# Will this change to a Trainium2 kernel pass its check?

The kernel runs 3 model parts in a row (fnetl, yuan, dsdec) on the 8 cores of one Trainium2 chip. It is written with Tile and Bass and kept as a source tree under src/, which a build step joins into one file. The check builds it, runs it in the instruction-level simulator with the race detector on, and compares the outputs with a reference. The source before the change passes.

## The change

~~~diff
--- a/src/common/constants.py
+++ b/src/common/constants.py
@@ -1,5 +1,6 @@
 import numpy as np
 from concourse import bass, mybir
+from src.common import warm
 from src.common.stream import Load
 COPY = mybir.ActivationFunctionType.Copy
 IDENT, TURN_Y, CAUSAL, TURN_D, BLOCKS, WIDTH = 0, 128, 256, 376, 440, 444
@@ -42,6 +43,7 @@
 def identities(kit):
     nc, dve, pool, a = kit.nc, kit.dve, kit.pool, kit.arena
     dve.hold(nc.gpsimd, dve.tick(nc.vector.memset(a["ONES_B"][:], 1.0)))
+    dve.hold(nc.tensor, warm.start(kit))
     nc.vector.memset(a["EPS"][:], 1e-6)
     for out in (a["CB"][:, :128], a["IDF"][:]):
         ins = nc.gpsimd.affine_select(out, a["ONES_B"][:], [[-1, 128]], mybir.AluOpType.is_equal, 0.0, channel_multiplier=1)
--- a/src/common/plan.py
+++ b/src/common/plan.py
@@ -24,6 +24,7 @@
 PLACES = {
     "CB": ("K", 0, (128, 444), bf),
     "ONES_B": ("K", 1280, (128, 128), bf),
+    "ZEROS": ("K", 4960, (128, 256), bf),
     "IDF": ("K", 1536, (128, 128), f32),
     "VECB": ("K", 2048, (128, 108), bf),
     "YGA": ("K", 2272, (128, 16), f32),
@@ -84,7 +85,7 @@
     "WO": ("B", 24576, (128, 2, 2048), bf),
     "WDN": ("C", 0, (128, 6, 2048), bf),
     "ZR": ("W12", 0, (128, 8, 40), bf),
-    "LNZ": ("K", 4960, (128, 80), f32),
+    "LNZ": ("K", 5472, (128, 80), f32),
     "RATEZ": ("W9", 0, (128, 8, 40), f32),
     "CRS": ("W1", 0, (128, 2, 320), f32),
     "GZ": ("C", 2560, (128, 8, 320), bf),
--- /dev/null
+++ b/src/common/warm.py
@@ -0,0 +1,8 @@
+def start(kit):
+    return kit.dve.tick(kit.nc.vector.memset(kit.arena["ZEROS"][:], 0.0))
+def fill(kit, bank, count):
+    a, out = kit.arena, kit.arena.bank(bank, 256)
+    for _ in range(count):
+        ins = kit.nc.tensor.matmul(out, a["ONES_B"][:], a["ZEROS"][:], start=True, stop=True)
+    return kit.pe.tick(ins)
+
--- a/src/dsdec/stage_out.py
+++ b/src/dsdec/stage_out.py
@@ -4,6 +4,7 @@
 def run(kit):
     nc, a, pe, act, dve = kit.nc, kit.arena, kit.pe, kit.act, kit.dve
     with kit.section("dsdec_out") as s:
+        kit.stream.feed(until="WD3:0", after=(kit.pool, kit.pool.tick(nc.gpsimd.nop())))
         turned = a.bank(2, 2 * KC * B, dtype=mybir.dt.bfloat16).rearrange("p (h k t) -> p h k t", h=2, k=KC)
         for head in range(2):
             for k in range(KC):
--- a/src/fnetl/dft.py
+++ b/src/fnetl/dft.py
@@ -1,5 +1,5 @@
 from concourse import mybir
-from src.common import constants
+from src.common import constants, warm
 from src.common.layout import cols
 from src.fnetl.config import KD, KP, KT, ROWS
 CT_BANKS = ((0, range(3)), (1, range(3, KT)))
@@ -26,6 +26,7 @@
 def partial_sums(kit, s, identity):
     nc, a, pe, act, dve, hold = kit.nc, kit.arena, kit.pe, kit.act, kit.dve, kit.stream.hold
     pt = a["PT"]
+    warm.fill(kit, P_BANKS[0], 18)
     kit.pool.hold(nc.tensor, identity)
     turned = turned_rows(kit)
     for i in range(KT):
--- a/src/fnetl/stage_ffn.py
+++ b/src/fnetl/stage_ffn.py
@@ -1,5 +1,5 @@
 from concourse import mybir
-from src.common import constants, evacuate, norm
+from src.common import constants, evacuate, norm, warm
 from src.common.constants import vec
 from src.common.layout import cols
 from src.fnetl.config import EVEN, HALF, KD, KF, ODD, ROWS, part_of
@@ -103,11 +103,12 @@
     a, pe, act, dve = kit.arena, kit.pe, kit.act, kit.dve
     with kit.section("fnetl_even_down") as s:
         down(kit, s, EVEN, EVEN_BANKS, made=AHEAD)
+        warm.fill(kit, EVEN_BANKS[0], 5)
         kit.stream.feed(until="LAT2", after=(pe, 1))
         s.ends_all(pe, act, dve)
         FoldHalves(kit, ("WQ", range(FIRST_FOLDS, KD))).steps(KD)
         s.last()
-        s.ends(pe, *a.get("H1", "WD1"))
+        s.ends(pe, *a.get("H1", "WD1", "ZEROS", "ONES_B"))
         s.ends(act, *a.get("WQ", "FOLD", "YGA"))
         s.ends(dve, *a.get("YGA", "WQ", "FOLD"))
 
--- a/src/fnetl/stage_rows.py
+++ b/src/fnetl/stage_rows.py
@@ -17,9 +17,9 @@
         dft.partial_sums(kit, s, constants.identities(kit))
         s.last()
         s.ends(kit.pool, *a.get("CB", "IDF", "ONES_B"))
-        s.ends(kit.pe, *a.get("CB", "CT", "CTT", "X", "XH", "IMW", "CD", "SD", "PT"))
+        s.ends(kit.pe, *a.get("ZEROS", "ONES_B", "CB", "CT", "CTT", "X", "XH", "IMW", "CD", "SD", "PT"))
         s.ends(kit.act, *a.get("CTT", "PT"))
-        s.ends(kit.dve, *a.get("CB", "ONES_B", "EPS", "MASKS", "IMW", "CTT", "PT"))
+        s.ends(kit.dve, *a.get("CB", "ONES_B", "ZEROS", "EPS", "MASKS", "IMW", "CTT", "PT"))
         s.ends_all(kit.pe, kit.act, kit.dve)
 def run(kit):
     nc, a, pe, act, dve, pool = kit.nc, kit.arena, kit.pe, kit.act, kit.dve, kit.pool
--- a/src/yuan/attend.py
+++ b/src/yuan/attend.py
@@ -79,6 +79,7 @@
     nc, a, pe, act, dve = kit.nc, kit.arena, kit.pe, kit.act, kit.dve
     p, heads = Projection(kit), [Head(kit, 0), Head(kit, 1)]
     folds = FoldHalves(kit, ("WV", range(KZ)))
+    p.blocks(s)
     for j in range(4):
         p.raw(j)
     s.ends(pe, *a.get("GZ", "WK", "WQ"))
@@ -98,12 +99,12 @@
     p.turn(2)
     folds.steps(2)
     p.turn_leaves(2, act)
-    p.blocks(s)
     act.hold(nc.tensor, p.turned[1][1])
     dve.hold(nc.tensor, p.products[2])
     heads[0].score()
     p.turn(3)
-    dve.hold(nc.tensor, p.by_block)
+    kit.pool.hold(nc.tensor, p.by_block)
+    dve.hold(nc.tensor, folds.added[-1])
     act.hold(nc.tensor, p.rates_out)
     p.values(0)
     heads[0].maxima()
--- a/src/yuan/project.py
+++ b/src/yuan/project.py
@@ -15,8 +15,8 @@
     def blocks(self, s):
         kit, a = self.kit, self.kit.arena
         by_block = a["GZC"][:].rearrange("p k (r t) -> p k r t", r=8)
-        self.by_block = kit.dve.tick(kit.nc.vector.tensor_copy(by_block, self.z.rearrange("p r k t -> p k r t")))
-        s.ends(kit.dve, *a.get("GZ", "GZC"))
+        self.by_block = kit.pool.tick(kit.nc.gpsimd.tensor_copy(by_block, self.z.rearrange("p r k t -> p k r t")))
+        s.ends(kit.pool, *a.get("GZ", "GZC"))
     def raw(self, j):
         name, head = ORDER[j]
         out = self.kit.arena.bank(RAW[j], T)
--- a/src/yuan/stage_finish.py
+++ b/src/yuan/stage_finish.py
@@ -18,13 +18,13 @@
         for part in range(2):
             bank = a.bank(BANKS[part], 320).rearrange("p (m t) -> p m t", m=KZ)
             n = dve.tick(nc.vector.tensor_tensor(y[:, :, :, part], bank, a["X2"][:, KZ * part : KZ * part + KZ, :], ADD))
+        kit.stream.feed(until="WD3:5", after=(dve, n), window=2)
         dve.hold(nc.tensor, n)
         rows = a.bank(2, 1024, rows=2 * ROWS, dtype=mybir.dt.bfloat16)
         for j in range(KZ):
             both = y[:, j].rearrange("p t h -> p (t h)")
             ins = nc.tensor.transpose(rows[:, 128 * j : 128 * j + 128], both, a["CB"][:, :128])
         pe.hold(nc.scalar, pe.tick(ins))
-        kit.stream.feed(until="WD3:5", after=(pe, pe.n), window=2)
         act.tick(nc.scalar.copy(a["Y1R"][:], rows))
         s.ends(act, a["Y1R"])
         s.last()
~~~

## Review

The diff adds warm matmuls, a ZEROS tile at K offset 4960, a gpsimd copy in Projection.blocks and earlier stream.feed calls. This listing is to find out which files make up src and where the arena, queue, stream and section code lies.

~~~text
$ wc -l src/*
     1 src/NAME
   206 src/build.py
    33 src/common/arena.py
    67 src/common/constants.py
    27 src/common/evacuate.py
    81 src/common/exchange.py
    15 src/common/fold.py
    20 src/common/kit.py
    14 src/common/layout.py
    13 src/common/lines.py
    53 src/common/norm.py
   169 src/common/plan.py
    33 src/common/section.py
    60 src/common/stream.py
    24 src/dsdec/config.py
    29 src/dsdec/loads.py
    42 src/dsdec/new_token.py
   124 src/dsdec/stage_attend.py
    56 src/dsdec/stage_cache.py
    82 src/dsdec/stage_ffn.py
    31 src/dsdec/stage_finish.py
    34 src/dsdec/stage_out.py
   109 src/dsdec/stage_queries.py
    23 src/fnetl/config.py
    84 src/fnetl/dft.py
    17 src/fnetl/loads.py
   112 src/fnetl/stage_ffn.py
    59 src/fnetl/stage_norm.py
    40 src/fnetl/stage_rows.py
     5 src/main.py
   112 src/schedule.py
   143 src/yuan/attend.py
    20 src/yuan/config.py
    23 src/yuan/enter.py
    19 src/yuan/loads.py
    36 src/yuan/prepare.py
    79 src/yuan/project.py
    23 src/yuan/stage_attention.py
    92 src/yuan/stage_ffn.py
    33 src/yuan/stage_finish.py
    36 src/yuan/stage_norm.py
  2279 total
~~~

The listing gave src/common/plan.py as the placement file, with arena.py, section.py, kit.py, lines.py and stream.py beside it. This read asks which tiles lie in region K near 4960 to 5792, and what sizes the regions have.

~~~text
$ cat -n src/common/plan.py | sed -n '1,80p'
1	from concourse import mybir
2	bf, f32 = mybir.dt.bfloat16, mybir.dt.float32
3	REGIONS = {
4	    "K": 7552,
5	    "A": 44032,
6	    "B": 32768,
7	    "C": 24576,
8	    "D": 16384,
9	    "F": 27648,
10	    "H": 12288,
11	    "OUT": 10240,
12	    "IN": 10240,
13	    "W1": 2560,
14	    "W2": 6144,
15	    "W6": 4864,
16	    "W7": 1280,
17	    "W8": 1280,
18	    "W9": 1664,
19	    "W11": 4096,
20	    "W12": 768,
21	    "W13": 1920,
22	    "W14": 2304,
23	}
24	PLACES = {
25	    "CB": ("K", 0, (128, 444), bf),
26	    "ONES_B": ("K", 1280, (128, 128), bf),
27	    "IDF": ("K", 1536, (128, 128), f32),
28	    "VECB": ("K", 2048, (128, 108), bf),
29	    "YGA": ("K", 2272, (128, 16), f32),
30	    "EPS": ("K", 2336, (128, 1), f32),
31	    "TURN3": ("K", 2368, (128, 2), bf),
32	    "COS2": ("K", 2400, (128, 320), bf),
33	    "SIN2": ("K", 3040, (128, 320), bf),
34	    "M3": ("K", 3680, (128, 128), bf),
35	    "STAT": ("K", 4064, (128, 64), f32),
36	    "LNR": ("K", 4320, (128, 160), f32),
37	    "GCR": ("K", 4960, (3, 512), bf),
38	    "QP": ("K", 5984, (128, 5, 3, 32), bf),
39	    "IMW": ("K", 6944, (128, 2, 128), bf),
40	    "MASKS": ("K", 7488, (128, 3), f32),
41	    "X": ("A", 0, (128, 5, 512), bf),
42	    "CD": ("A", 5120, (128, 4, 1024), bf),
43	    "SD": ("A", 13312, (128, 4, 1024), bf),
44	    "CT": ("A", 21504, (80, 2, 2, 640), bf),
45	    "X1R": ("C", 0, (128, 2, 8, 40), f32),
46	    "CTT": ("A", 26624, (128, 5, 320), bf),
47	    "PT": ("A", 29824, (128, 4, 2, 160), bf),
48	    "XH": ("A", 32384, (80, 2, 512), bf),
49	    "PS": ("A", 34432, (128, 2, 8, 80), bf),
50	    "PX": ("W8", 0, (128, 8, 80), bf),
51	    "TABF": ("C", 8768, (128, 316), f32),
52	    "VECR": ("C", 10816, (128, 128), bf),
53	    "CSN": ("C", 11584, (80, 2, 4, 64), bf),
54	    "Y0R": ("W11", 2048, (128, 1024), bf),
55	    "H1": ("C", 12800, (128, 4, 640), bf),
56	    "WU1": ("D", 0, (128, 8, 512), bf),
57	    "WD1": ("D", 8192, (128, 4, 1024), bf),
58	    "FOLD": ("H", 0, (128, 4, 256), bf),
59	    "VS": ("W1", 0, (128, 8, 80), f32),
60	    "CV": ("W2", 0, (128, 8, 80), f32),
61	    "SQ": ("W2", 2560, (128, 8, 80), bf),
62	    "X1B0": ("W2", 3840, (128, 8, 40), bf),
63	    "X1B1": ("W2", 4480, (128, 8, 40), bf),
64	    "VB": ("W7", 0, (128, 8, 80), bf),
65	    "Y0T": ("W8", 0, (128, 8, 80), bf),
66	    "SUME": ("C", 17920, (128, 8, 320), bf),
67	    "CVE": ("C", 7680, (128, 8, 40), f32),
68	    "SQE": ("C", 8960, (128, 8, 40), bf),
69	    "VBE": ("C", 9600, (128, 8, 40), bf),
70	    "VSE": ("C", 10240, (128, 8, 40), f32),
71	    "SUM0": ("H", 2048, (128, 8, 320), bf),
72	    "SUM1": ("H", 7168, (128, 8, 320), bf),
73	    "OUT0": ("OUT", 0, (128, 8, 320), bf),
74	    "OUT1": ("OUT", 5120, (128, 8, 320), bf),
75	    "IN0": ("IN", 0, (128, 8, 320), bf),
76	    "IN1": ("IN", 5120, (128, 8, 320), bf),
77	    "GATE0": ("A", 0, (128, 8, 688), bf),
78	    "UP0": ("A", 11008, (128, 8, 688), bf),
79	    "GATE1": ("A", 22016, (128, 8, 688), bf),
80	    "UP1": ("A", 33024, (128, 8, 688), bf),
~~~

GCR stands at K 4960 with 512 bf16 per row on 3 partitions, so 4960 to 5984, and ZEROS and the moved LNZ both share bytes with it only in partitions 0 to 2. This read asks what Section.ends and ends_all register.

~~~text
$ cat -n src/common/section.py | sed -n '1,33p'
1	class Section:
2	    def __init__(self, kit, name):
3	        self.kit, self.done = kit, {}
4	        self.guard = kit.tc.tile_critical(name=name, done=self.done)
5	    def __enter__(self):
6	        for line in self.kit.lines:
7	            line.n = 0
8	        self.kit.arena.touched.clear()
9	        self.kit.arena.used.clear()
10	        self.kit.stream.enter(self)
11	        self.guard.__enter__()
12	        return self
13	    def ends(self, line, *tensors):
14	        self.at(line.sem, line.n, tensors)
15	    def ends_all(self, *lines):
16	        for line in lines:
17	            self.ends(line, *(self.kit.arena.banks[i] for i in sorted(self.kit.arena.touched)))
18	    def at(self, sem, value, tensors):
19	        self.done.setdefault((sem, value), []).extend(t[:] for t in tensors)
20	    def last(self):
21	        for line in self.kit.lines:
22	            if line.n:
23	                line.chain()
24	                line.tick(line.engine.nop())
25	                self.at(line.sem, line.n, ())
26	    def __exit__(self, *exc):
27	        self.kit.stream.close()
28	        listed = {t.name for tensors in self.done.values() for t in tensors}
29	        missing = {name for name in self.kit.arena.used if self.kit.arena.placed[name].name not in listed}
30	        assert exc[0] or not missing, f"done= leaves out {sorted(missing)}: the section would drain"
31	        for line in self.kit.lines:
32	            assert exc[0] or not line.n or (line.sem, line.n) in self.done, "last() is missing"
33	        return self.guard.__exit__(*exc)
~~~

The even half of the feed-forward stage gets five warm matmuls on EVEN_BANKS[0] after down. This read asks whether a reader of that bank is ordered before them.

~~~text
$ cat -n src/fnetl/stage_ffn.py | sed -n '1,80p'
1	from concourse import mybir
2	from src.common import constants, evacuate, norm
3	from src.common.constants import vec
4	from src.common.layout import cols
5	from src.fnetl.config import EVEN, HALF, KD, KF, ODD, ROWS, part_of
6	from src.yuan.prepare import FoldHalves
7	GELU, ALU = mybir.ActivationFunctionType.Gelu_apprx_tanh, mybir.AluOpType
8	ALL = 8 * HALF
9	BIAS_BANK = 7
10	EVEN_BANKS, AHEAD = (5, 6, 7, 0, 1, 2, 3, 4), 6
11	FIRST_FOLDS = 4
12	def residual(kit):
13	    nc, a, dve, pool = kit.nc, kit.arena, kit.dve, kit.pool
14	    both = a["STAT"][:, 0:KD]
15	    dve.hold(nc.gpsimd, dve.tick(nc.vector.tensor_tensor(both, vec(kit, "fnetl_b_a0"), vec(kit, "fnetl_b_m0down"), ALU.add)))
16	    for part in (ODD, EVEN):
17	        x, rate = a["X1R"][:, part], part_of(a["LNR"][:, 80 : 80 + ROWS], part)
18	        pool.tick(nc.gpsimd.tensor_tensor(x, part_of(a["CV"][:], part), norm.over(rate, KD), ALU.mult))
19	        pool.chain()
20	        pool.tick(nc.gpsimd.tensor_tensor(x, x, norm.along(both, HALF), ALU.add))
21	def bias_of(kit):
22	    return kit.arena["STAT"][:, KD : KD + KF]
23	def hidden_bias(kit):
24	    nc, a, pe, dve = kit.nc, kit.arena, kit.pe, kit.dve
25	    column, sums = vec(kit, "fnetl_b_a0"), a.bank(BIAS_BANK, KF)
26	    for m in range(KF):
27	        for k in range(KD):
28	            ins = nc.tensor.matmul(sums[:, m : m + 1], a["WU1"][:, k, cols(m)], column[:, k : k + 1], start=k == 0, stop=k == KD - 1)
29	    pe.hold(nc.vector, pe.tick(ins))
30	    return dve.tick(nc.vector.tensor_tensor(bias_of(kit), sums, vec(kit, "fnetl_b_m0up"), ALU.add))
31	def up(kit, part, banks, meanwhile=None):
32	    nc, a, pe, act = kit.nc, kit.arena, kit.pe, kit.act
33	    got, out = a[f"IN{part}"][:].rearrange("p r (k t) -> p r k t", k=KD), a["H1"][:, :, ALL * part : ALL * part + ALL]
34	    filled = []
35	    for m in range(KF):
36	        for k in range(KD):
37	            ins = nc.tensor.matmul(a.bank(banks[m], ALL), a["WU1"][:, k, cols(m)], got[:, :, k, :], start=k == 0, stop=k == KD - 1)
38	            if m == k == 0:
39	                pe.tick(ins)
40	        full = pe.tick(ins)
41	        if meanwhile:
42	            meanwhile(m)
43	        pe.hold(nc.scalar, full)
44	        filled.append(act.tick(nc.scalar.activation(out[:, m, :], a.bank(banks[m], ALL), GELU, bias=bias_of(kit)[:, m : m + 1])))
45	    return filled
46	def down_products(kit, part, blocks, outs, filled=None):
47	    nc, a = kit.nc, kit.arena
48	    hidden = a["H1"][:, :, ALL * part : ALL * part + ALL]
49	    for i, ks in enumerate((range(KF // 2), range(KF // 2, KF))):
50	        done = []
51	        if filled and blocks[0] == 0:
52	            kit.stream.hold(nc.tensor, f"WD1:{i}")
53	        for m, out in zip(blocks, outs):
54	            for k in ks:
55	                if filled and m == 0:
56	                    kit.act.hold(nc.tensor, filled[k])
57	                ins = nc.tensor.matmul(out, a["WD1"][:, k, cols(m)], hidden[:, k, :], start=k == 0, stop=k == KF - 1)
58	            done.append(ins)
59	    return done
60	def down(kit, s, part, banks, filled=None, made=0, meanwhile=None):
61	    def product(blocks, outs):
62	        return down_products(kit, part, blocks, outs, filled)
63	    evacuate.by_receiver(kit, s, KD, banks, product, per_part=KD, tokens=HALF, part=part, made=made, after_pair=meanwhile)
64	def odd(kit):
65	    nc, a, pe, act, dve, pool = kit.nc, kit.arena, kit.pe, kit.act, kit.dve, kit.pool
66	    with kit.section("fnetl_ffn") as s:
67	        residual(kit)
68	        s.ends(pool, a["X1R"])
69	        bias_done = hidden_bias(kit)
70	        constants.cast_tables_rest(kit)
71	        s.ends(dve, *a.get("TABF", "CB"))
72	        nc.scalar.preload_act_table(GELU)
73	        kit.stream.feed(until="CSN", after=(pe, 2))
74	        pe.hold(nc.gpsimd, 2)
75	        pool.chain()
76	        pool.tick(nc.gpsimd.nop())
77	        dve.hold(nc.tensor, bias_done)
78	        filled = up(kit, ODD, (0, 1, 2, 3))
79	        down(kit, s, ODD, (4, 5, 6, 7, 0, 1, 2, 3), filled)
80	        s.ends_all(pe, act, dve)
~~~

The partial_sums routine gets 18 warm matmuls on P_BANKS[0] ahead of the pool hold. This read asks who writes and reads that bank later, and whether a literal pe count is used.

~~~text
$ cat -n src/fnetl/dft.py | sed -n '1,80p'
1	from concourse import mybir
2	from src.common import constants
3	from src.common.layout import cols
4	from src.fnetl.config import KD, KP, KT, ROWS
5	CT_BANKS = ((0, range(3)), (1, range(3, KT)))
6	P_BANKS = (2, 3, 4, 5)
7	V_BANKS = (6, 7, 0, 1)
8	W_BANKS = (2, 3)
9	PAIR = 2 * ROWS
10	def turned_rows(kit):
11	    nc, a, pe, done = kit.nc, kit.arena, kit.pe, []
12	    kit.stream.hold(nc.tensor, "CT")
13	    for bank, blocks in CT_BANKS:
14	        turned, at = a.bank(bank, 2 * PAIR * len(blocks), dtype=mybir.dt.bfloat16), 0
15	        for i in blocks:
16	            for c in range(2):
17	                for w in range(2):
18	                    ins = nc.tensor.transpose(turned[:, at : at + ROWS], a["CT"][:, c, w, cols(i)], a["CB"][:ROWS, :ROWS])
19	                    at += ROWS
20	        line, engine, copy = (kit.act, nc.scalar, nc.scalar.copy) if bank else (kit.dve, nc.vector, nc.vector.tensor_copy)
21	        pe.hold(engine, pe.tick(ins))
22	        done.append((line, line.tick(copy(a["CTT"][:, blocks.start : blocks.stop, :].rearrange("p i n -> p (i n)"), turned))))
23	    return done
24	def pair_of(kit, bank):
25	    return kit.arena.bank(bank, 2 * PAIR).rearrange("p (w m t) -> p w m t", w=2, m=2)
26	def partial_sums(kit, s, identity):
27	    nc, a, pe, act, dve, hold = kit.nc, kit.arena, kit.pe, kit.act, kit.dve, kit.stream.hold
28	    pt = a["PT"]
29	    kit.pool.hold(nc.tensor, identity)
30	    turned = turned_rows(kit)
31	    for i in range(KT):
32	        if i % 2 == 0:
33	            hold(nc.tensor, f"X{i}")
34	        for (line, count), (_, blocks) in zip(turned, CT_BANKS):
35	            if i == blocks.start:
36	                line.hold(nc.tensor, count)
37	        for m in range(KP):
38	            ins = nc.tensor.matmul(a.bank(P_BANKS[m], 2 * PAIR), a["X"][:, i, cols(m)], a["CTT"][:, i, :], start=i == 0, stop=i == KT - 1)
39	            if i == KT - 1:
40	                pe.tick(ins)
41	    ready = []
42	    for m in range(KP):
43	        both = a.bank(P_BANKS[m], 2 * PAIR).rearrange("p (c n) -> p c n", c=2)
44	        line, copy, scaled = (act, nc.scalar.copy, nc.scalar.mul) if m % 2 else (dve, nc.vector.tensor_copy, nc.vector.tensor_scalar_mul)
45	        pe.hold(line.engine, pe.n - KP + 1 + m)
46	        copy(pt[:, m, 0, :], both[:, 0, :])
47	        ready.append((line, line.tick(scaled(pt[:, m, 1, :], both[:, 1, :], -1.0))))
48	    masked = constants.masked_identities(kit, identity)
49	    for k in range(KP):
50	        if k == KP - 1:
51	            hold(nc.tensor, "XH")
52	            dve.hold(nc.tensor, masked)
53	            for m in range(KP):
54	                for w in range(2):
55	                    out, x, ones = pair_of(kit, V_BANKS[m])[:, w], a["XH"][:, w, cols(m)], a["IMW"][:ROWS, :, :ROWS]
56	                    nc.tensor.matmul(out, x, ones, start=False, stop=False, skip_group_check=True)
57	        line, count = ready[k]
58	        line.hold(nc.tensor, count)
59	        for c, place in enumerate(("CD", "SD")):
60	            if k % 2 == 0:
61	                hold(nc.tensor, f"{place}{k}")
62	            last = k == KP - 1 and c == 1
63	            for m in range(KD):
64	                ins = nc.tensor.matmul(
65	                    pair_of(kit, V_BANKS[m % KP])[:, :, m // KP, :], a[place][:, k, cols(m)], pt[:, k, c, :],
66	                    start=k == c == 0 and m < KP, stop=last, skip_group_check=True,
67	                )
68	                if last and m >= KP:
69	                    line, copy = (dve, nc.vector.tensor_copy) if m % 2 else (act, nc.scalar.copy)
70	                    pe.hold(line.engine, pe.tick(ins))
71	                    line.tick(copy(a["PS"][:, :, m % KP :: KP, :], pair_of(kit, V_BANKS[m % KP])))
72	    s.ends(act, a["PS"])
73	    s.ends(dve, a["PS"])
74	def whole_sums(kit, s, meanwhile):
75	    nc, a, pe = kit.nc, kit.arena, kit.pe
76	    banks = [a.bank(bank, 4 * ROWS) for bank in W_BANKS]
77	    half = lambda ap, h: ap[:, 4 * h : 4 * h + 4, :].rearrange("p m t -> p (m t)")
78	    for h, bank in enumerate(banks):
79	        for w in range(2):
80	            nc.tensor.matmul(bank, a["IMW"][:, w, :], half(a["PS"][:, w], h), start=w == 0, stop=False)
~~~

The change moves blocks to the head of the attention section and swaps its wait to the pool line, with a new wait on folds.added[-1]. This read asks which orders on PE the dve wait on by_block carried beyond GZC.

~~~text
$ cat -n src/yuan/attend.py | sed -n '60,139p'
60	                at, cols = STARTS[j] + first - TT[j][0], TT[j][1]
61	                block = a["P"][:rows, self.head, i, TT[j][0] : TT[j][0] + cols]
62	                ins = nc.tensor.transpose(flat[:cols, at : at + rows], block, a["CB"][:rows, :rows])
63	        return kit.pe.tick(ins)
64	    def turned_leave(self, full, line, engine):
65	        kit, a = self.kit, self.kit.arena
66	        copy = kit.nc.scalar.copy if line is kit.act else kit.nc.vector.tensor_copy
67	        flat = a.bank(TURNED[self.head], 600, dtype=mybir.dt.bfloat16)
68	        kit.pe.hold(engine, full)
69	        for j, (first, rows) in enumerate(TT):
70	            ins = copy(a["PTT"][:rows, self.head, j, : T - first], flat[:rows, STARTS[j] : STARTS[j] + T - first])
71	        return line.tick(ins)
72	    def mix(self):
73	        a, out = self.kit.arena, self.kit.arena.bank(MIXED[self.head], T)
74	        for j, (first, rows) in enumerate(TT):
75	            v = a["V"][:rows, j, 128 * self.head : 128 * self.head + 128]
76	            ins = self.kit.nc.tensor.matmul(out[:, first:], v, a["PTT"][:rows, self.head, j, : T - first], start=j == 0, stop=j == 2)
77	        return self.kit.pe.tick(ins)
78	def run(kit, s, output):
79	    nc, a, pe, act, dve = kit.nc, kit.arena, kit.pe, kit.act, kit.dve
80	    p, heads = Projection(kit), [Head(kit, 0), Head(kit, 1)]
81	    folds = FoldHalves(kit, ("WV", range(KZ)))
82	    for j in range(4):
83	        p.raw(j)
84	    s.ends(pe, *a.get("GZ", "WK", "WQ"))
85	    p.scale_tables()
86	    p.product(0)
87	    p.product(1)
88	    folds.steps(2)
89	    p.product(2)
90	    folds.steps(2)
91	    p.product(3)
92	    folds.steps(2)
93	    p.turn(0)
94	    p.turn(1)
95	    p.turn_leaves(0, act)
96	    p.turn_leaves(1, act)
97	    p.rates(4)
98	    p.turn(2)
99	    folds.steps(2)
100	    p.turn_leaves(2, act)
101	    p.blocks(s)
102	    act.hold(nc.tensor, p.turned[1][1])
103	    dve.hold(nc.tensor, p.products[2])
104	    heads[0].score()
105	    p.turn(3)
106	    dve.hold(nc.tensor, p.by_block)
107	    act.hold(nc.tensor, p.rates_out)
108	    p.values(0)
109	    heads[0].maxima()
110	    p.values_leave(0, act)
111	    p.turn_leaves(3, dve)
112	    heads[0].exponentials()
113	    act.hold(nc.tensor, p.values_out[0][1])
114	    p.values(1)
115	    p.values_leave(1, act)
116	    act.hold(nc.tensor, p.turned[2][1])
117	    dve.hold(nc.tensor, p.turned[3][1])
118	    heads[1].score()
119	    heads[1].maxima()
120	    heads[1].exponentials()
121	    p.values(2)
122	    s.ends(pe, *a.get("GZC", "WV"))
123	    heads[0].normalise()
124	    p.values_leave(2, dve)
125	    act.hold(nc.tensor, heads[0].raised[0])
126	    full = heads[0].turn()
127	    turned = heads[0].turned_leave(full, act, nc.scalar)
128	    heads[1].normalise()
129	    for line, count in p.values_out:
130	        line.hold(nc.tensor, count)
131	    act.hold(nc.tensor, turned)
132	    mixed = heads[0].mix()
133	    full = heads[1].turn()
134	    turned = heads[1].turned_leave(full, dve, nc.vector)
135	    pe.hold(nc.scalar, mixed)
136	    act.hold(nc.tensor, act.tick(nc.scalar.copy(a["MIX"][:, 0, :], a.bank(MIXED[0], T))))
137	    for m in range(AHEAD // 2):
138	        output(0, m)
139	    dve.hold(nc.tensor, turned)
~~~

Projection holds by_block, turned and products. This read asks which engine writes and reads each projection bank and tile and which waits guard them.

~~~text
$ cat -n src/yuan/project.py | sed -n '1,79p'
1	from concourse import mybir
2	from src.common.constants import TURN_Y
3	from src.yuan.config import KZ, SCALE, T, TT
4	MULT = mybir.AluOpType.mult
5	ORDER = (("WK", 0), ("WQ", 0), ("WK", 1), ("WQ", 1))
6	RAW, TURNED = (0, 1, 2, 3), (6, 7, 6, 7)
7	VALUES = ((4, 0), (4, 256), (7, 0))
8	class Projection:
9	    def __init__(self, kit):
10	        self.kit, a = kit, kit.arena
11	        self.z = a["GZ"][:].rearrange("p r (k t) -> p r k t", k=KZ)
12	        self.full, self.products, self.turns, self.turned, self.values_full, self.values_out = [], [], [], [], [], []
13	        self.rate = a["RATEZ"][:].rearrange("p r t -> p (r t)")
14	        self.column = a["STAT"][:, 56:59]
15	    def blocks(self, s):
16	        kit, a = self.kit, self.kit.arena
17	        by_block = a["GZC"][:].rearrange("p k (r t) -> p k r t", r=8)
18	        self.by_block = kit.dve.tick(kit.nc.vector.tensor_copy(by_block, self.z.rearrange("p r k t -> p k r t")))
19	        s.ends(kit.dve, *a.get("GZ", "GZC"))
20	    def raw(self, j):
21	        name, head = ORDER[j]
22	        out = self.kit.arena.bank(RAW[j], T)
23	        for k in range(KZ):
24	            w = self.kit.arena[name][:, k, 128 * head : 128 * head + 128]
25	            ins = self.kit.nc.tensor.matmul(out, w, self.z[:, :, k, :], start=k == 0, stop=k == KZ - 1)
26	        self.full.append(self.kit.pe.tick(ins))
27	    def scale_tables(self):
28	        for c, table in enumerate(self.kit.arena.get("COS2", "SIN2")):
29	            ins = self.kit.nc.vector.tensor_tensor(self.kit.arena["CRS"][:, c, :], table[:], self.rate, MULT)
30	        self.kit.dve.tick(ins)
31	        self.kit.dve.chain()
32	    def product(self, j):
33	        kit, nc, a = self.kit, self.kit.nc, self.kit.arena
34	        kit.pe.hold(nc.vector, self.full[j])
35	        for c in range(2):
36	            ins = nc.vector.tensor_tensor(a[f"AB{j // 2}"][:, j % 2, c, :], a.bank(RAW[j], T), a["CRS"][:, c, :], MULT)
37	        self.products.append(kit.dve.tick(ins))
38	    def rates(self, bank):
39	        kit, nc = self.kit, self.kit.nc
40	        out = kit.arena.bank(bank, len(TT))
41	        for i, (first, count) in enumerate(TT):
42	            ins = nc.tensor.matmul(out[:count, i : i + 1], self.rate[:1, first : first + count], kit.arena["IDF"][:1, :1], start=True, stop=True)
43	        kit.pe.hold(nc.scalar, kit.pe.tick(ins))
44	        nc.scalar.copy(self.column[:120, 0:2], out[:120, 0:2])
45	        self.rates_out = kit.act.tick(nc.scalar.copy(self.column[:80, 2:3], out[:80, 2:3]))
46	    def turn(self, j):
47	        kit, nc, a = self.kit, self.kit.nc, self.kit.arena
48	        if j >= 2:
49	            line, count = self.turned[j - 2]
50	            line.hold(nc.tensor, count)
51	        kit.dve.hold(nc.tensor, self.products[j])
52	        out, ab = a.bank(TURNED[j], T), a[f"AB{j // 2}"][:, j % 2]
53	        nc.tensor.matmul(out, a["CB"][:, :128], ab[:, 0, :], start=True, stop=False)
54	        ins = nc.tensor.matmul(out, a["CB"][:, TURN_Y : TURN_Y + 128], ab[:, 1, :], start=False, stop=True)
55	        self.turns.append(kit.pe.tick(ins))
56	    def turn_leaves(self, j, line):
57	        kit, nc = self.kit, self.kit.nc
58	        out, scale = kit.arena.bank(TURNED[j], T), SCALE if ORDER[j][0] == "WQ" else 1.0
59	        kit.pe.hold(line.engine, self.turns[j])
60	        scaled = nc.scalar.mul if line is kit.act else nc.vector.tensor_scalar_mul
61	        self.turned.append((line, line.tick(scaled(kit.arena["QK"][:, j, :], out, scale))))
62	    def values(self, i):
63	        kit, (first, count), (bank, at) = self.kit, TT[i], VALUES[i]
64	        out = kit.arena.bank(bank, 256, rows=count, at=at)
65	        for k in range(KZ):
66	            z = kit.arena["GZC"][:, k, first : first + count]
67	            ins = kit.nc.tensor.matmul(out, z, kit.arena["WV"][:, k, :], start=k == 0, stop=k == KZ - 1)
68	        self.values_full.append(kit.pe.tick(ins))
69	    def values_leave(self, i, line):
70	        kit, nc, count, (bank, at) = self.kit, self.kit.nc, TT[i][1], VALUES[i]
71	        kit.pe.hold(line.engine, self.values_full[i])
72	        kit.act.hold(line.engine, self.rates_out)
73	        scaled = nc.scalar.mul if line is kit.act else nc.vector.tensor_scalar_mul
74	        ins = scaled(kit.arena["V"][:count, i, :], kit.arena.bank(bank, 256, rows=count, at=at), self.column[:count, i : i + 1])
75	        self.values_out.append((line, line.tick(ins)))
76	def keys(kit, head):
77	    return kit.arena["QK"][:, ORDER.index(("WK", head)), :]
78	def queries(kit, head):
79	    return kit.arena["QK"][:, ORDER.index(("WQ", head)), :]
~~~

The down routine hands EVEN_BANKS to evacuate.by_receiver with six blocks made ahead; EVEN_BANKS[0] is bank 5. This read asks which engine reads bank 5 and whether PE waits for it before the new fill.

~~~text
$ cat -n src/common/evacuate.py | sed -n '1,27p'
1	from src.common import fold
2	def by_receiver(kit, s, blocks, banks, product, *, per_part, tokens, part=0, made=0, after_pair=None, after_part=None):
3	    nc, a, pe = kit.nc, kit.arena, kit.pe
4	    left = []
5	    for first in range(0, blocks, 2):
6	        pair, outs = (first, first + 1), []
7	        for m in pair:
8	            if m >= len(banks):
9	                line, count = left[m - len(banks)]
10	                line.hold(nc.tensor, count)
11	            outs.append(a.bank(banks[m % len(banks)], 8 * tokens))
12	        full = [pe.tick(ins) for ins in product(pair, outs)] if first >= made else [0, 0]
13	        for m, out, count in zip(pair, outs, full):
14	            line, engine = (kit.dve, nc.vector) if m % 2 else (kit.act, nc.scalar)
15	            copy = nc.vector.tensor_copy if m % 2 else nc.scalar.copy
16	            if count:
17	                pe.hold(engine, count)
18	            to = fold.part_view(kit, part + m // per_part, per_part)
19	            left.append((line, line.tick(copy(to[:, :, m % per_part, :], out.rearrange("p (s t) -> p s t", s=8)))))
20	        if after_pair:
21	            after_pair(first)
22	        if first % per_part == per_part - 2:
23	            whole = part + first // per_part
24	            s.ends(kit.act, a[f"OUT{whole}"])
25	            s.ends(kit.dve, a[f"OUT{whole}"])
26	            if after_part:
27	                after_part(whole)
~~~

Evacuation reads bank 5 on ACT at block 0, and PE holds only for block numbers of at least eight, so those lines show no PE wait before the fill. This read asks how even_up and even_down order PE, act and dve.

~~~text
$ cat -n src/fnetl/stage_ffn.py | sed -n '80,112p'
80	        s.ends_all(pe, act, dve)
81	        s.last()
82	        s.ends(pool, *a.get("CV", "STAT", "LNR"))
83	        s.ends(pe, *a.get("IN0", "H1", "WU1", "WD1", "VECB"))
84	        s.ends(act, *a.get("H1", "STAT"))
85	        s.ends(dve, *a.get("STAT", "VECB"))
86	def even_up(kit):
87	    nc, a, pe, act, dve = kit.nc, kit.arena, kit.pe, kit.act, kit.dve
88	    with kit.section("fnetl_even_up") as s:
89	        folds = FoldHalves(kit, ("WK", range(KD)))
90	        up(kit, EVEN, (4, 5, 6, 7), lambda m: folds.steps(2))
91	        kit.stream.feed(until="WV", after=(pe, 2))
92	        nc.scalar.preload_act_table_set(norm.TABLES)
93	        s.ends_all(pe, act)
94	        s.last()
95	        s.ends(pe, *a.get("IN1", "WU1"))
96	        s.ends(act, *a.get("H1", "STAT", "WK", "FOLD", "YGA"))
97	        s.ends(dve, *a.get("YGA", "WK", "FOLD"))
98	def even_down_ahead(kit, first, last):
99	    for m in range(first, last, 2):
100	        pair = (m, m + 1)
101	        kit.pe.tick(down_products(kit, EVEN, pair, [kit.arena.bank(EVEN_BANKS[n], ALL) for n in pair])[-1])
102	def even_down(kit):
103	    a, pe, act, dve = kit.arena, kit.pe, kit.act, kit.dve
104	    with kit.section("fnetl_even_down") as s:
105	        down(kit, s, EVEN, EVEN_BANKS, made=AHEAD)
106	        kit.stream.feed(until="LAT2", after=(pe, 1))
107	        s.ends_all(pe, act, dve)
108	        FoldHalves(kit, ("WQ", range(FIRST_FOLDS, KD))).steps(KD)
109	        s.last()
110	        s.ends(pe, *a.get("H1", "WD1"))
111	        s.ends(act, *a.get("WQ", "FOLD", "YGA"))
112	        s.ends(dve, *a.get("YGA", "WQ", "FOLD"))
~~~

Section hands a done map to tc.tile_critical; whether overlapping bytes are tracked by address decides the ZEROS, GCR and GZC hazards. This grep asks where docs describe tile_critical with done.

~~~text
$ grep -rnE 'tile_critical|done=' docs
(library or docs, not printed)
~~~

The docs grep named 02-tile.md lines 118 to 160. This read asks what section entry orders.

~~~text
$ cat -n docs/trainium-docs/programming-models/02-tile.md | sed -n '116,166p'
(library or docs, not printed)
~~~

Section rules showed that, with done=, Tile orders a body instruction after earlier work on its own tensors but adds no wait between body instructions. The new hold in attend.py names folds.added[-1], and folds feed WV to PE. This read asks how FoldHalves fills added and which engine ticks it.

~~~text
$ cat -n src/yuan/prepare.py | sed -n '1,36p'
1	from concourse import mybir
2	from src.yuan.config import KZ
3	ALU = mybir.AluOpType
4	RING = 4
5	class FoldHalves:
6	    def __init__(self, kit, *pieces):
7	        self.kit, self.todo, self.added = kit, [(place, k) for place, blocks in pieces for k in blocks], []
8	    def steps(self, count):
9	        kit, nc = self.kit, self.kit.nc
10	        for _ in range(min(count, len(self.todo))):
11	            (place, k), n = self.todo.pop(0), len(self.added)
12	            w, high = kit.arena[place], kit.arena["FOLD"][:, n % RING, :]
13	            if k == 0 or n == 0:
14	                kit.stream.hold(nc.scalar, place)
15	            if n >= RING:
16	                kit.dve.hold(nc.scalar, self.added[n - RING])
17	            low, high_gain = (kit.arena["YGA"][:, at : at + 1] for at in (k, k + KZ))
18	            kit.act.hold(nc.vector, kit.act.tick(nc.scalar.mul(high, w[:, k + KZ, :], high_gain)))
19	            self.added.append(kit.dve.tick(nc.vector.scalar_tensor_tensor(w[:, k, :], w[:, k, :], low, high, ALU.mult, ALU.add)))
20	def turn_angles(kit, banks):
21	    nc, a, pe, dve = kit.nc, kit.arena, kit.pe, kit.dve
22	    with kit.section("yuan_angles") as s:
23	        turned = []
24	        for c, bank in enumerate(banks):
25	            out = a.bank(bank, 320)
26	            for i in range(4):
27	                for half in (slice(0, 64), slice(64, 128)):
28	                    ins = nc.tensor.matmul(out[half, 80 * i : 80 * i + 80], a["CSN"][:, c, i, :], a["CB"][:80, :80], start=True, stop=True)
29	            turned.append((out, pe.tick(ins)))
30	        for (out, count), place in zip(turned, a.get("COS2", "SIN2")):
31	            pe.hold(nc.vector, count)
32	            dve.tick(nc.vector.tensor_copy(place[:], out))
33	        s.last()
34	        s.ends(pe, *a.get("CSN", "CB"))
35	        s.ends(dve, *a.get("COS2", "SIN2"))
36	        s.ends_all(pe, dve)
~~~

folds.added is ticked on dve per fold. This check asks whether the unordered fill of bank 5 in fnetl_even_down is reported.

## Verdict

1. Bank 5, fnetl_even_down. Before, PE computed only blocks 6 and 7 here, into banks 3 and 4 (EVEN_BANKS, stage_ffn.py line 10). evacuate.py lines 13 to 19 copy block 0 out of bank 5 on ACT. PE waits for a copy only when m >= 8 (lines 8 to 10), and down passes filled=None, so PE has no wait on ACT's copy of block 0. The new warm.fill writes columns 0 to 255 of bank 5 after blocks 6 and 7 with no hold. Tile adds no wait between body instructions, so ACT's read and PE's write are unordered. This likely fires.
2. First section: PE holds dve after ZEROS is set; dve order covers ONES_B. Later matmuls on bank 2 are PE's own. The count in dft.py line 45 is relative. Closed.
3. K bytes: ZEROS ends at 4960 + 512 = 5472, where LNZ starts. GCR, 4960 to 5984, overlaps both; with done=, Tile orders tensors that alloc_sbuf_tensor_at put on shared bytes under different names at section edges, and the done maps list ZEROS. Closed.
4. GZC: values waits for the pool copy, and folds.added[-1] restores the WV wait that the dve wait carried. Closed for data.

Forecast: data race.

## The check

~~~text
tile_stack_fnetl_yuan_dsdec.py: 40 modules, 2128 lines
E   concourse.bass_interp.WorkerRaceCondition: Worker process crashed during simulation: 1 (exit code 1), 2 (exit code 1), 3 (exit code 1), 4 (exit code 1), 5 (exit code 1), 6 (exit code 1), 7 (exit code 1), 8 (exit code 1)
E   Worker 1 raised bass_rust.PsumBankConflict: PSUM bank conflict (core 0): PE WRITE(bank5) and the earlier Activation READ(bank5) both use PSUM bank 5, partitions 0-31, and nothing orders them: the earlier instruction is Activation instruction #59 and engine PE is only synchronized with Activation instructions through #58. Two engines may not access one 2048-byte PSUM bank within the same 32-partition quadrant at the same time, reads included and whether or not their bytes overlap (here partitions 0-127 on Activation and 0-127 on PE): the bank is one single-ported RAM per partition and the hardware does not arbitrate. On trn2 the NEFF runs to completion and NRT reports TRAINIUM_NC_ERROR_TYPE_PSUM_COLLISION (NRT_EXEC_COMPLETED_WITH_ERR, code 1004), a colliding read can return corrupted data and a colliding Activation or DVE write is mostly dropped; measured for every pairing of a PE write, an Activation read or write and a DVE read or write in one block, clean across quadrants and across banks. Order the two with a semaphore wait, or put them on different banks. (neuron-cc's schedul
E   Prior Instruction I-1188 : ACT TensorCopy wait:S[line_pe]>=51 out=[dt.bfloat16@timed_kernel/OUT1_1187_set:[[2560, 128], [320, 8], [1, 40]]] in=[dt.float32@bank5_set:[[512, 128], [1, 320]]]  update:S[line_act]++1 layer=timed_kernel
E   Current Instruction I-1206 :  PE Matmult out=[dt.float32@bank5_set:[[512, 128], [1, 256]]] in=[dt.bfloat16@timed_kernel/ZEROS_160_set:[[256, 128], [1, 256]], dt.bfloat16@timed_kernel/ONES_B_157_set:[[128, 128], [1, 128]]] start_tensor_calc=True stop_tensor_calc=True tile_size=(128, 128) tile_position=(0, 0)  layer=timed_kernel
E   Prior READ AP: PhysicalAccessPattern(ap=[[512, 128], [1, 320]], offset=0, dtype=dt.float32, dynamic_ap_info=None, memref='bank5', memsetref='bank5_set', shape_register=None, bass_ap=None)
E   Current WRITE AP: PhysicalAccessPattern(ap=[[512, 128], [1, 256]], offset=0, dtype=dt.float32, dynamic_ap_info=None, memref='bank5', memsetref='bank5_set', shape_register=None, bass_ap=None)
E   Prior Instruction Traceback:
E     File "test_sim_stack_fnetl_yuan_dsdec.py", line 1161, in test_tile_stack_fnetl_yuan_dsdec
E       _rtest()
E     File "test_sim_stack_fnetl_yuan_dsdec.py", line 867, in test_tile_stack_fnetl_yuan_dsdec
E       _ret = tile_stack_fnetl_yuan_dsdec_kernel(tc, ins, outs)
E     File "src/main.py:5, in tile_stack_fnetl_yuan_dsdec_kernel
E       schedule__run(tc, ins, outs)
E     File "src/schedule.py:26, in schedule__run
E       schedule__fnetl(kit)
E     File "src/schedule.py:56, in schedule__fnetl
E       fnetl_stage_ffn__even_down(kit)
E     File "src/fnetl/stage_ffn.py:105, in fnetl_stage_ffn__even_down
E       fnetl_stage_ffn__down(kit, s, fnetl_config__EVEN, fnetl_stage_ffn__EVEN_BANKS, made=fnetl_stage_ffn__AHEAD)
E     File "src/fnetl/stage_ffn.py:63, in fnetl_stage_ffn__down
E       common_evacuate__by_receiver(kit, s, fnetl_config__KD, banks, product, per_part=fnetl_config__KD, tokens=fnetl_config__HALF, part=part, made=made, after_pair=meanwhile)
E     File "src/common/evacuate.py:19, in common_evacuate__by_receiver
E       left.append((line, line.tick(copy(to[:, :, m % per_part, :], out.rearrange("p (s t) -> p s t", s=8)))))
E   Current Instruction Traceback:
E     File "test_sim_stack_fnetl_yuan_dsdec.py", line 1161, in test_tile_stack_fnetl_yuan_dsdec
E       _rtest()
E     File "test_sim_stack_fnetl_yuan_dsdec.py", line 867, in test_tile_stack_fnetl_yuan_dsdec
E       _ret = tile_stack_fnetl_yuan_dsdec_kernel(tc, ins, outs)
E     File "src/main.py:5, in tile_stack_fnetl_yuan_dsdec_kernel
E       schedule__run(tc, ins, outs)
E     File "src/schedule.py:26, in schedule__run
E       schedule__fnetl(kit)
E     File "src/schedule.py:56, in schedule__fnetl
E       fnetl_stage_ffn__even_down(kit)
E     File "src/fnetl/stage_ffn.py:106, in fnetl_stage_ffn__even_down
E       common_warm__fill(kit, fnetl_stage_ffn__EVEN_BANKS[0], 5)
E     File "src/common/warm.py:6, in common_warm__fill
E       ins = kit.nc.tensor.matmul(out, a["ONES_B"][:], a["ZEROS"][:], start=True, stop=True)
E   (The other workers' errors are in this exception's `raised`, and on stderr.)
1 failed
~~~

## Finding the cause

The run reports PE writing bank 5 in warm.fill against ACT instruction #59, the block 0 copy, with PE synchronized through #58. The question for this patch is whether one PE wait on that copy suffices for the whole run.

The message names PSUM bank 5: the PE matmul of warm.fill, called at src/fnetl/stage_ffn.py line 106, writes it, and the ACT copy at src/common/evacuate.py line 19, blocks to OUT1, reads it. Both lie in section fnetl_even_down. EVEN_BANKS[0] is 5, the bank of block 0, and AHEAD is 6, so that block was computed in fnetl_norm and is copied here by ACT, as its first tick of the section. PE computes blocks 6 and 7 into banks 3 and 4 with no wait on ACT's copy of block 0, because evacuate.py lines 8 to 10 wait only for m >= 8 and down passes filled=None, and then runs the fill. With done=, Tile orders a body instruction after earlier work on its own tensors, and adds no wait between body instructions. The change set it off by adding the fill without a wait for that copy.

~~~diff
--- a/src/fnetl/stage_ffn.py
+++ b/src/fnetl/stage_ffn.py
@@ -103,6 +103,7 @@
     a, pe, act, dve = kit.arena, kit.pe, kit.act, kit.dve
     with kit.section("fnetl_even_down") as s:
         down(kit, s, EVEN, EVEN_BANKS, made=AHEAD)
+        act.hold(kit.nc.tensor, 1)
         warm.fill(kit, EVEN_BANKS[0], 5)
         kit.stream.feed(until="LAT2", after=(pe, 1))
         s.ends_all(pe, act, dve)
~~~

The conflict on bank 5 should go away, since the first ACT tick of the section is the copy of block 0, and PE now waits for it before the fill. The wait closes no cycle, as that copy waits on no PE tick of this section. The rest of the run likely passes.

~~~text
tile_stack_fnetl_yuan_dsdec.py: 40 modules, 2129 lines
Relative error of output 0 in the simulator: 3.311e-03
Relative error of output 1 in the simulator: 6.543e-03
Relative error of output 2 in the simulator: 7.509e-03
1 passed
~~~

## Why

In src/fnetl/stage_ffn.py, the added warm.fill makes PE write bank 5 (EVEN_BANKS[0]) inside section fnetl_even_down. Block 0, computed ahead, is copied out of that bank into OUT1 by ACT in the same section (src/common/evacuate.py line 19). PE computes blocks 6 and 7 into banks 3 and 4, and evacuate.py lines 8 to 10 make PE wait for a copy only from block 8 on, so nothing ordered the fill after ACT's read. The first run raised PsumBankConflict on bank 5: the copy is ACT instruction #59, and PE was synchronized only through #58. With one added line before the fill, act.hold(kit.nc.tensor, 1), the second run passed.

To carry away: in these runs, the fill of bank 5 in fnetl_even_down failed without a PE wait on ACT's copy of block 0, and held with one.

Read before the verdict: src/common/plan.py:1-80, src/common/section.py:1-33, src/fnetl/stage_ffn.py:1-80, src/fnetl/dft.py:1-80, src/yuan/attend.py:60-139, src/yuan/project.py:1-79, src/common/evacuate.py:1-27, src/fnetl/stage_ffn.py:80-112, docs/trainium-docs/programming-models/02-tile.md:116-166, src/yuan/prepare.py:1-36.
